# Will this change to a Trainium2 kernel pass its check?

The kernel runs 3 model parts in a row (loftr, wavlm, wan) on the 8 cores of one Trainium2 chip. It is written with Tile and Bass and kept as a source tree under src/, which a build step joins into one file. The check builds it, runs it in the instruction-level simulator with the race detector on, and compares the outputs with a reference. The source before the change passes.

## The change

~~~diff
--- a/src/common/stream.py
+++ b/src/common/stream.py
@@ -24,10 +24,10 @@
         lane.up(engine.dma_start(out=dst, in_=src), 16)
         lane.holds(holds, at=lane.n)
         return lane, lane.n
-    def halves(self, key, dst, w, parts=2):
+    def halves(self, key, dst, w, parts=2, only=None):
         src = weight_view(w)
         kt = src.shape[1]
-        for i in range(parts):
+        for i in range(parts) if only is None else [only]:
             rows = slice(i * kt // parts, (i + 1) * kt // parts)
             self.at[(*key, i)] = self.load(dst[:, rows, :], src[:, rows, :], dst)
 def weight_view(w):
--- a/src/loftr/front.py
+++ b/src/loftr/front.py
@@ -26,9 +26,9 @@
     s.small.up(nc.scalar.dma_start(out=t["l_bv"][0:1, :], in_=ins["loftr_b_v"].unsqueeze(0)), 16)
     s.small.holds(t["l_bias"], t["l_bv"], t["l_vrows"])
     s.rows.holds(t["l_vrows"])
-def later_loads(s, t, ins, names):
+def later_loads(s, t, ins, names, only=None):
     for name in names:
-        s.halves(("l", name), t["l_w" + name.lstrip("m")], ins["loftr_w_" + name])
+        s.halves(("l", name), t["l_w" + name.lstrip("m")], ins["loftr_w_" + name], only=only)
 def tokens_in(h, s, k, t):
     nc, pe, dve = h.nc, h.pe, h.dve
     bank = h.bank[0]
--- a/src/schedule.py
+++ b/src/schedule.py
@@ -43,13 +43,15 @@
     x.scatter((l["l_got"][:, :], l["l_send"][:, :]), pattern=ROWS)
     with s.block(h, "stream_loftr_o", gate=l["l_got"]):
         loftr_front.later_loads(s, l, ins, ("o",))
+        loftr_front.later_loads(s, l, ins, ("mup",), only=0)
     loftr.queries(h, k, l)
     loftr.prefix(h, k, l)
     x.scatter((l["l_pab"][:, :], l["l_pre"][:, :]), pattern=ROWS)
     loftr.inside(h, k, l)
     wan.mem_columns(h, k, n)
     with s.block(h, "stream_wavlm", gate=l["l_pab"], small=[s.late, s.bias]):
-        loftr_front.later_loads(s, l, ins, ("mup", "mdown"))
+        loftr_front.later_loads(s, l, ins, ("mup",), only=1)
+        loftr_front.later_loads(s, l, ins, ("mdown",))
         wavlm_loads.bias_loads(s.bias, nc.sync, w, ins)
         wavlm_loads.loads(s, w, ins, ("k", "v", "q"))
         wavlm_loads.small_loads(h, s.late, nc.sync, k, w, ins)
@@ -58,12 +60,14 @@
     loftr.feed_forward(h, k, l)
     with s.block(h, "stream_wavlm_o"):
         wavlm_loads.loads(s, w, ins, ("o",))
+        wan_loads.slot_columns(h, s, n, ins)
     wavlm.project(h, s, k, w, l["l_y"], l["l_y"][:, :, 0:NA])
     window(x, w)
     loftr.rows_out(h, k, l)
     wan.keep_warm(h, k, 10)
+    wavlm.attention(h, k, w)
     wavlm.vector_table(h, k, w)
-    wavlm.attention(h, k, w, l["l_y"], l["l_y"][:, :, 0:NA])
+    wavlm.close_attention(h, k, w, l["l_y"], l["l_y"][:, :, 0:NA])
     with s.block(h, "stream_mod", gate=w["w_vn"], small=[s.late]):
         wan_loads.late_small(h, s.late, nc.sync, n, ins)
         wan_loads.mod_columns(s, n, ins, 0)
@@ -74,9 +78,8 @@
     wan.modulation(h, k, n)
     x.gather((n["n_modg"][:, :].rearrange("p (r c) -> p r c", r=8), n["n_msend"][:, :]), stream="mod")
     y0.send(x, l["l_ynat"], w["w_xg1"][:, :, :, :])
-    with s.block(h, "stream_slots", gate=w["w_xg1"]):
-        wan_loads.slot_columns(h, s, n, ins)
-        wan_loads.square(s, n, ins, "cq", range(0, 1))
+    with s.block(h, "stream_cq0", gate=w["w_xg1"]):
+        wan_loads.square(s, n, ins, "cq", range(0, 2))
     wavlm.feed_forward(h, k, w)
     x.scatter(*((flat(w[f"w_parts{c}"]), flat(w[f"w_part{c}"])) for c in range(2)))
     wan.rope_tables(h, k, n)
@@ -84,14 +87,14 @@
     wan.fold(h, n, range(0, 3))
     wan.keep_warm(h, k, 8)
     with s.block(h, "stream_cq2", gate=w["w_parts1"]):
-        wan_loads.square(s, n, ins, "cq", range(1, 2))
+        wan_loads.square(s, n, ins, "cq", range(2, 4))
     wavlm.finish(h, k, w)
     wan.input_norm(h, k, n, w)
     x.gather((flat(n["n_ng"]), flat3(n["n_wn"])))
     wan.fold(h, n, range(3, 6))
     wan.keep_warm(h, k, 12)
-    with s.block(h, "stream_cq3", gate=n["n_ng"]):
-        wan_loads.square(s, n, ins, "cq", range(2, 4))
+    with s.block(h, "stream_o", gate=n["n_ng"]):
+        wan_loads.square(s, n, ins, "o", range(0, 3))
     wan.queries_keys(h, k, n)
     x.gather((n["n_sg"][:, :], n["n_srow"][:, :]), pattern="R p f -> S (R p) f")
     x.after(n["n_sg"][:, :])
@@ -101,7 +104,8 @@
     wan.keep_warm(h, k, 6, bank=5)
     x.settle("quiet")
     with s.block(h, "stream_co", gate=n["n_sg"]):
-        wan_loads.square(s, n, ins, "o", range(0, 4))
+        wan_loads.square(s, n, ins, "o", range(3, 4))
+        wan_loads.square(s, n, ins, "co", range(0, 3))
     wan.self_attention(h, k, n)
     x.scatter((flat(n["n_recv"]), flat(n["n_send"])))
     wan.normal_keys(h, k, n)
@@ -110,7 +114,7 @@
     wan.zeros(h, n)
     wavlm.rows_out(h, k, w)
     with s.block(h, "stream_last", gate=n["n_recv"]):
-        wan_loads.square(s, n, ins, "co", range(0, 4))
+        wan_loads.square(s, n, ins, "co", range(3, 4))
     wan.token_stages(h, k, n, w)
     with s.block(h, "stream_ffn"):
         wan_loads.feed_forward(s, n, ins)
--- a/src/wavlm/close.py
+++ b/src/wavlm/close.py
@@ -15,8 +15,6 @@
     nc, pe, act, dve = h.nc, h.pe, h.act, h.dve
     bank = h.bank[2]
     matmul.bias_cols(nc, bank[:, 0:384], t["w_bias"][:, 3, :], k["pick64"], 6, N)
-    pe.wait(act, act.n)
-    pe.wait(dve, dve.n)
     done = pe.up(matmul.weight_cols(nc, bank, t["w_wo"], t["w_mixT"], range(KT), 6, N))
     dve.wait(pe, done)
     x1 = dve.up(nc.vector.tensor_tensor(t["w_x1"][:, :, :], bank[:, 0:384].rearrange("p (k n) -> p k n", n=N), x, ALU.add))
--- a/src/wavlm/layer.py
+++ b/src/wavlm/layer.py
@@ -21,16 +21,20 @@
         h.nc.gpsimd.memset(k["rows2"][:, :], 0.0)
         h.pool.up(h.nc.gpsimd.memset(t["w_qbd"][:, :, :, :], 0.0))
         h.pool.holds(t["w_qbd"], k["rows2"])
-def attention(h, k, t, src, view):
+def attention(h, k, t):
     with h.section("wavlm_attend"):
-        used = [*h.bank[0:5], *h.bank[6:8]]
         attend.window_attention(h, k, t)
+        h.pe.holds(*_names(t, "kg", "qbd", "pos", "p", "vn", "pT"), k["ident"], k["flip"], *h.bank[0:5])
+        h.act.holds(*_names(t, "p", "pT", "neg", "sum", "mixT"), *h.bank[0:5])
+        h.dve.holds(*_names(t, "p", "pT", "neg", "sum", "mixT"), *h.bank[0:5])
+def close_attention(h, k, t, src, view):
+    with h.section("wavlm_close"):
+        used = [h.bank[2], *h.bank[6:8]]
         close.project(h, k, t, view)
         h.table(GELU)
-        h.pe.holds(*_names(t, "kg", "qbd", "pos", "p", "vn", "pT", "mixT", "wo", "bias", "x1b", "sq"), *used)
-        h.pe.holds(*(k[n] for n in ("ident", "flip", "pick64", "ones")))
-        h.act.holds(*_names(t, "p", "pT", "neg", "sum", "mixT", "x1", "x1b", "c", "sq", "rs", "n"), k["vecs2"], *used)
-        h.dve.holds(*_names(t, "p", "pT", "neg", "sum", "mixT", "x1", "c", "rs", "n"), src, k["vecs2"], *used)
+        h.pe.holds(*_names(t, "mixT", "wo", "bias", "x1b", "sq"), k["pick64"], k["ones"], k["ident"], *used)
+        h.act.holds(*_names(t, "x1", "x1b", "c", "sq", "rs", "n"), k["vecs2"], *used)
+        h.dve.holds(*_names(t, "x1", "c", "rs", "n"), src, k["vecs2"], *used)
 def feed_forward(h, k, t):
     with h.section("wavlm_ffn"):
         bias = k["vecs2"][:, B_UP : B_UP + FF_TILES]
~~~

## Review

The change moves weight loads earlier, splits attention into two parts and drops two waits before the output projection. This look reads src/schedule.py from the top: in which order do the blocks, gates and layer calls stand before the change?

~~~text
$ cat -n src/schedule.py | sed -n '1,80p'
1	from src.common import consts
2	from src.common.arena import Arena, BF16
3	from src.common.exchange import ROWS, Exchange
4	from src.common.lanes import Hands, Lane
5	from src.common.root import Rows
6	from src.common.stream import Stream
7	from src.loftr import front as loftr_front
8	from src.loftr import layer as loftr
9	from src.loftr import plan as loftr_plan
10	from src.loftr.config import NA, NB
11	from src.wan import layer as wan
12	from src.wan import loads as wan_loads
13	from src.wan import plan as wan_plan
14	from src.wavlm import layer as wavlm
15	from src.wavlm import plan as wavlm_plan
16	from src.wavlm import qkv as wavlm_loads
17	from src.wavlm.exchange import window
18	def flat(t, pattern="p a b c -> p a (b c)"):
19	    return t[:, :, :, :].rearrange(pattern)
20	def flat3(t):
21	    return t[:, :, :].rearrange("p a b -> p (a b)")
22	def run(tc, ins, outs):
23	    nc = tc.nc
24	    arena = Arena(nc)
25	    h = Hands(tc)
26	    s = Stream(tc)
27	    x = Exchange(tc)
28	    s.small, s.rows, s.late, s.bias = (Lane(tc, None, n) for n in ("small", "rows", "late", "bias"))
29	    k = arena.plan(consts.ROWS)
30	    l, w, n = arena.plan(loftr_plan.ROWS), arena.plan(wavlm_plan.ROWS), arena.plan(wan_plan.ROWS)
31	    ins = {name: v[:] for name, v in ins.items()}
32	    ins["table"] = nc.inline_tensor(consts.table_data(), name="table_in")[:, :]
33	    ins["percore"] = nc.inline_tensor(consts.per_core_data().reshape(8 * 128, consts.PER_CORE), name="percore_in")[:, :]
34	    y0, y1 = Rows(nc, "y0_all", NA + NB, BF16), Rows(nc, "y1_all", NA, BF16)
35	    loftr.opening(h, s, k, l, ins)
36	    with s.block(h, "stream_loftr", small=[s.late, s.bias]):
37	        wan_loads.mem_rows(s, n, ins)
38	        wan_loads.cross_columns(s, n, ins)
39	        wan_loads.bias_rows(s.late, nc.sync, n, ins)
40	        for rows in (y0, y1):
41	            rows.clear(s.bias, nc.sync, k["zero"])
42	    wavlm.zeros(h, k, w)
43	    x.scatter((l["l_got"][:, :], l["l_send"][:, :]), pattern=ROWS)
44	    with s.block(h, "stream_loftr_o", gate=l["l_got"]):
45	        loftr_front.later_loads(s, l, ins, ("o",))
46	    loftr.queries(h, k, l)
47	    loftr.prefix(h, k, l)
48	    x.scatter((l["l_pab"][:, :], l["l_pre"][:, :]), pattern=ROWS)
49	    loftr.inside(h, k, l)
50	    wan.mem_columns(h, k, n)
51	    with s.block(h, "stream_wavlm", gate=l["l_pab"], small=[s.late, s.bias]):
52	        loftr_front.later_loads(s, l, ins, ("mup", "mdown"))
53	        wavlm_loads.bias_loads(s.bias, nc.sync, w, ins)
54	        wavlm_loads.loads(s, w, ins, ("k", "v", "q"))
55	        wavlm_loads.small_loads(h, s.late, nc.sync, k, w, ins)
56	        wan_loads.vector_rows(h, s.late, nc.sync, k["rows2"], ins)
57	    loftr.closing(h, k, l, n)
58	    loftr.feed_forward(h, k, l)
59	    with s.block(h, "stream_wavlm_o"):
60	        wavlm_loads.loads(s, w, ins, ("o",))
61	    wavlm.project(h, s, k, w, l["l_y"], l["l_y"][:, :, 0:NA])
62	    window(x, w)
63	    loftr.rows_out(h, k, l)
64	    wan.keep_warm(h, k, 10)
65	    wavlm.vector_table(h, k, w)
66	    wavlm.attention(h, k, w, l["l_y"], l["l_y"][:, :, 0:NA])
67	    with s.block(h, "stream_mod", gate=w["w_vn"], small=[s.late]):
68	        wan_loads.late_small(h, s.late, nc.sync, n, ins)
69	        wan_loads.mod_columns(s, n, ins, 0)
70	        wan_loads.mod_columns(s, n, ins, 1)
71	        wavlm_loads.ffn_loads(s, w, ins)
72	    x.gather(*((flat(w[f"w_xg{c}"]), flat3(w[f"w_nb{c}"])) for c in range(2)))
73	    wan.cond(h, k, n)
74	    wan.modulation(h, k, n)
75	    x.gather((n["n_modg"][:, :].rearrange("p (r c) -> p r c", r=8), n["n_msend"][:, :]), stream="mod")
76	    y0.send(x, l["l_ynat"], w["w_xg1"][:, :, :, :])
77	    with s.block(h, "stream_slots", gate=w["w_xg1"]):
78	        wan_loads.slot_columns(h, s, n, ins)
79	        wan_loads.square(s, n, ins, "cq", range(0, 1))
80	    wavlm.feed_forward(h, k, w)
~~~

The order up to line 80 is shown. Next question: which blocks and calls follow line 80 in src/schedule.py?

~~~text
$ cat -n src/schedule.py | sed -n '80,140p'
80	    wavlm.feed_forward(h, k, w)
81	    x.scatter(*((flat(w[f"w_parts{c}"]), flat(w[f"w_part{c}"])) for c in range(2)))
82	    wan.rope_tables(h, k, n)
83	    wan.spread(h, k, n)
84	    wan.fold(h, n, range(0, 3))
85	    wan.keep_warm(h, k, 8)
86	    with s.block(h, "stream_cq2", gate=w["w_parts1"]):
87	        wan_loads.square(s, n, ins, "cq", range(1, 2))
88	    wavlm.finish(h, k, w)
89	    wan.input_norm(h, k, n, w)
90	    x.gather((flat(n["n_ng"]), flat3(n["n_wn"])))
91	    wan.fold(h, n, range(3, 6))
92	    wan.keep_warm(h, k, 12)
93	    with s.block(h, "stream_cq3", gate=n["n_ng"]):
94	        wan_loads.square(s, n, ins, "cq", range(2, 4))
95	    wan.queries_keys(h, k, n)
96	    x.gather((n["n_sg"][:, :], n["n_srow"][:, :]), pattern="R p f -> S (R p) f")
97	    x.after(n["n_sg"][:, :])
98	    x.gather((n["n_kv2g"][:, :, :, :, :].rearrange("p t a r c -> p (t a) r c"), flat(n["n_kvs2"], "p t a c -> p (t a) c")),
99	             pattern="R p j c -> S p j R c", stream="quiet")
100	    wan.values_rope(h, k, n)
101	    wan.keep_warm(h, k, 6, bank=5)
102	    x.settle("quiet")
103	    with s.block(h, "stream_co", gate=n["n_sg"]):
104	        wan_loads.square(s, n, ins, "o", range(0, 4))
105	    wan.self_attention(h, k, n)
106	    x.scatter((flat(n["n_recv"]), flat(n["n_send"])))
107	    wan.normal_keys(h, k, n)
108	    wan.turn_keys(h, k, n)
109	    wan.keep_warm(h, k, 3)
110	    wan.zeros(h, n)
111	    wavlm.rows_out(h, k, w)
112	    with s.block(h, "stream_last", gate=n["n_recv"]):
113	        wan_loads.square(s, n, ins, "co", range(0, 4))
114	    wan.token_stages(h, k, n, w)
115	    with s.block(h, "stream_ffn"):
116	        wan_loads.feed_forward(s, n, ins)
117	    x.gather(*((flat(n[f"n_hg{c}"]), flat3(n[f"n_h3{c}"])) for c in range(4)))
118	    y1.send(x, w["w_ynat"], n["n_hg3"][:, :, :, :])
119	    gate = nc.sync.keepalive_nop([nc.sync.lower_ap(n["n_hg3"][:, :, :, :])])
120	    with tc.issue_after(gate.ins):
121	        y0.store(nc.sync, outs[0][0 : 8 * NA, :], 0, NA)
122	        y0.store(nc.sync, outs[0][8 * NA :, :], NA, NB)
123	        y1.store(nc.sync, outs[1][:, :])
124	    wan.keep_warm(h, k, 10)
125	    x.settle()
126	    wan.feed_forward(h, k, n)
127	    x.scatter(*((flat(n[f"n_parts{c}"]), flat(n[f"n_part{c}"])) for c in range(4)))
128	    wan.finish(h, k, n)
129	    yall = [n[f"n_yall{b}"] for b in range(2)]
130	    x.direct([y[:, :, :] for y in yall], lambda rank: [(y[:, rank, :], n[f"n_ynat{b}"][:, :]) for b, y in enumerate(yall)],
131	             lambda rank: [0], "root")
132	    x.finish()
133	    for b, y in enumerate(yall):
134	        dst = outs[2][:, b * 768 : b * 768 + 768].rearrange("(r p) f -> p r f", p=NA)
135	        (nc.sync, nc.scalar)[b].dma_start(out=dst, in_=y[:, :, :])
~~~

Lines 81 to 135 of src/schedule.py list the later blocks. Next question: what do section, up, holds and wait do in src/common/lanes.py?

~~~text
$ cat -n src/common/lanes.py | sed -n '1,80p'
1	from contextlib import contextmanager
2	LN_EXP, GELU = "natural_log_exp_and_others", "gelu_apprx_tanh_and_others"
3	class Lane:
4	    def __init__(self, tc, engine, name):
5	        self.e, self.sem, self.n, self.held = engine, tc.alloc_semaphore(name), 0, []
6	    def up(self, ins, by=1):
7	        ins.then_inc(self.sem, by)
8	        self.n += by
9	        return self.n
10	    def then(self, ins):
11	        self.wait(self, self.up(ins))
12	        return self.n
13	    def wait(self, lane, count):
14	        if count:
15	            self.e.wait_ge(lane.sem, count)
16	    def holds(self, *tensors, at=None):
17	        self.held.append((at, [t[:] for t in tensors]))
18	class Hands:
19	    def __init__(self, tc):
20	        self.tc, self.nc = tc, tc.nc
21	        nc = tc.nc
22	        self.pe, self.act, self.dve, self.pool = (
23	            Lane(tc, e, n) for e, n in ((nc.tensor, "pe"), (nc.scalar, "act"), (nc.vector, "dve"), (nc.gpsimd, "pool"))
24	        )
25	        self.sp = Lane(tc, nc.sync, "sp")
26	        self.lanes = [self.pe, self.act, self.dve, self.pool, self.sp]
27	        self._me = {}
28	        self.bank = [nc.alloc_psum_tensor(f"bank{i}", [128, 512]) for i in range(8)]
29	    def me(self, engine):
30	        key = str(engine.engine)
31	        if key not in self._me:
32	            self._me[key] = engine.partition_id()
33	        return self._me[key]
34	    def table(self, name):
35	        self.nc.scalar.preload_act_table_set(name)
36	    @contextmanager
37	    def section(self, name, extra=()):
38	        done = {}
39	        lanes = [*self.lanes, *extra]
40	        for lane in lanes:
41	            lane.n, lane.held = 0, []
42	        with self.tc.tile_critical(name=name, done=done):
43	            yield
44	            for lane in lanes:
45	                assert lane.n or not lane.held, f"{name}: {lane.sem} holds tensors but never counts"
46	                if lane.n:
47	                    done[(lane.sem, lane.n)] = []
48	                for at, tensors in lane.held:
49	                    done.setdefault((lane.sem, at or lane.n), []).extend(tensors)
~~~

Lines 36 to 49 of src/common/lanes.py answer: section resets each lane's n to 0, opens tile_critical, and hands over a done map from (semaphore, count) to held tensors. So the two dropped waits name counts that a new section starts at 0. Hazards so far: the split's order on w_mixT, and early loads into shared bytes. Next question: where does src/wan/plan.py place the cq, o, co, slot and modulation weights?

~~~text
$ cat -n src/wan/plan.py | sed -n '1,80p'
1	from src.common.arena import BF16, F32
2	ROWS = [
3	    ("n_wmod", [128, 12, 1152], BF16, "W1", 36864),
4	    *((f"n_wo{q}", [128, 3, 1536], BF16, "W1", 9216 * q) for q in range(4)),
5	    *((f"n_wcq{q}", [128, 3, 1536], BF16, "W1", 36864 + 9216 * q) for q in range(4)),
6	    *((f"n_wco{q}", [128, 3, 1536], BF16, "W2", 9216 * q) for q in range(4)),
7	    ("n_wup", [128, 12, 560], BF16, "W1", 0),
8	    ("n_wdown", [112, 5, 1536], BF16, "W1", 13440),
9	    *((f"n_hg{c}", [128, 8, 3, 64], BF16, "W1", 36864 + 3072 * c) for c in range(4)),
10	    *((f"n_part{c}", [128, 8, 3, 64], BF16, "W1", 49152 + 3072 * c) for c in range(4)),
11	    *((f"n_parts{c}", [128, 8, 3, 64], BF16, "W1", 61440 + 3072 * c) for c in range(4)),
12	    ("n_raw", [128, 12, 3, 256], BF16, "W1", 0),
13	    ("n_wckv", [128, 12, 384], BF16, "WM", 18432),
14	    ("n_wf", [128, 6, 6, 128], BF16, "WF", 0),
15	    ("n_mem", [128, 2, 1536], BF16, "W2", 36864),
16	    ("n_memT", [128, 12, 256], BF16, "W2", 27648),
17	    ("n_junk", [128, 1536], BF16, "AC", 33472),
18	    ("n_junk32", [128, 2, 3, 128], F32, "W2", 30720),
19	    ("n_kvs2", [128, 2, 2, 192], BF16, "W1", 18432),
20	    ("n_kv2g", [128, 2, 2, 8, 192], BF16, "WM", 0),
21	    ("n_k2T", [128, 12, 256], BF16, "WM", 12288),
22	    ("n_modg", [128, 72], F32, "CK", 15456),
23	    ("n_mods", [128, 72], F32, "CK", 15744),
24	    ("n_sc", [128, 12], BF16, "CK", 16032),
25	    ("n_mod0", [128, 12], BF16, "CK", 16064),
26	    ("n_bslot", [128, 8], F32, "CK", 16096),
27	    ("n_btmp", [128, 6], F32, "CK", 16320),
28	    ("n_msend", [128, 9], F32, "CK", 16160),
29	    ("n_gg", [128, 12], F32, "CK", 16224),
30	    ("n_r2", [128, 2], F32, "CK", 16288),
31	    ("n_bias", [12, 4, 128], BF16, "CK", 7264),
32	    ("n_bckv", [1, 384], BF16, "CK", 5152),
33	    ("n_wn", [128, 6, 64], BF16, "AC", 29888),
34	    ("n_ng", [128, 8, 6, 64], BF16, "W2", 18432),
35	    ("n_csn", [128, 12, 64], BF16, "W1", 64512),
36	    ("n_dup", [128, 12, 128], BF16, "W2", 24576),
37	    ("n_cs", [128, 2, 768], BF16, "WM", 24576),
38	    ("n_kq", [128, 1792], BF16, "AC", 0),
39	    ("n_rot", [128, 1792], BF16, "AC", 3584),
40	    ("n_sqr", [128, 2, 512], BF16, "AC", 7168),
41	    ("n_t1", [128, 2, 512], BF16, "AC", 9216),
42	    ("n_t2", [128, 2, 512], BF16, "AC", 33472),
43	    ("n_rk", [128, 512], F32, "AC", 11264),
44	    ("n_p", [128, 3, 512], BF16, "AC", 13312),
45	    ("n_v", [128, 4, 256], BF16, "AC", 16384),
46	    ("n_pT", [128, 4, 768], BF16, "WM", 18432),
47	    ("n_srow", [1, 1024], BF16, "AC", 25280),
48	    ("n_sg", [8, 1024], BF16, "AC", 31424),
49	    ("n_neg", [128, 6], F32, "AC", 23296),
50	    ("n_tot", [128, 6], F32, "AC", 23328),
51	    ("n_rq", [128, 6], F32, "AC", 23360),
52	    ("n_send", [128, 8, 2, 64], BF16, "AC", 18432),
53	    ("n_recv", [128, 8, 2, 64], BF16, "AC", 20480),
54	    ("n_mixB", [128, 4, 64], BF16, "AC", 22784),
55	    ("n_x2", [128, 12, 64], F32, "W2", 36864),
56	    ("n_x2b", [128, 12, 64], BF16, "W2", 39936),
57	    ("n_x3", [128, 12, 64], F32, "W2", 41472),
58	    ("n_x3b", [128, 12, 64], BF16, "W2", 44544),
59	    ("n_q2p", [128, 6, 4, 64], BF16, "AC", 0),
60	    ("n_p2", [128, 6, 256], BF16, "AC", 3072),
61	    ("n_pT2", [128, 12, 128], BF16, "AC", 6144),
62	    ("n_cmix", [128, 12, 64], BF16, "AC", 9216),
63	    ("n_c", [128, 12, 64], F32, "AC", 10752),
64	    ("n_sq", [128, 12, 64], BF16, "AC", 13824),
65	    ("n_n", [128, 12, 64], BF16, "AC", 15360),
66	    *((f"n_h3{c}", [128, 3, 64], BF16, "AC", 16896 + 384 * c) for c in range(4)),
67	    ("n_rs", [128, 64], F32, "AC", 22528),
68	    ("n_hid", [112, 5, 512], BF16, "WM", 18432),
69	    ("n_y", [128, 12, 64], BF16, "AC", 0),
70	    ("n_ynat0", [64, 768], BF16, "AC", 3072),
71	    ("n_ynat1", [64, 768], BF16, "AC", 4608),
72	    ("n_yall0", [64, 8, 768], BF16, "WM", 0),
73	    ("n_yall1", [64, 8, 768], BF16, "AC", 6144),
74	]
~~~

src/wan/plan.py puts n_kvs2 at W1 18432, which is n_wo2's start (9216*2), and n_dup and n_ng inside n_wco2 (W2 18432 to 27648). This look reads src/wan/loads.py: which tiles do slot_columns and square load?

~~~text
$ cat -n src/wan/loads.py | sed -n '1,80p'
1	from concourse import bass
2	from src.common.stream import weight_view
3	from src.wan.config import B_MOD, B_SLOT, B_UP, COND, G_CK, G_CQ, G_SLOT
4	def slots(me):
5	    return (me // 2) * 3 + (me % 2) * 2, (me // 2) * 3 + 1
6	def vector_rows(h, lane, engine, rows, ins):
7	    lane.holds(rows)
8	    def up(dst, src):
9	        lane.up(engine.dma_start(out=dst, in_=src), 16)
10	    def lines(name):
11	        return ins["wan_" + name].rearrange("(n p) -> n p", p=128)
12	    up(rows[COND : COND + 12, :], ins["wan_cond"].rearrange("o (n p) -> (o n) p", p=128))
13	    up(rows[B_MOD : B_MOD + 9, :], lines("b_mod"))
14	    heads = slots(h.me(engine))
15	    for i, name in enumerate(("b_q", "b_k", "b_v")):
16	        for j in range(2):
17	            up(rows[B_SLOT + 2 * i + j : B_SLOT + 2 * i + j + 1, :], lines(name)[bass.ds(heads[j], 1), :])
18	    for i, name in enumerate(("g_qn", "g_kn")):
19	        for j in range(2):
20	            up(rows[G_SLOT + 2 * i + j : G_SLOT + 2 * i + j + 1, :], lines(name)[bass.ds(heads[j], 1), :])
21	    up(rows[G_CQ : G_CQ + 12, :], lines("g_cqn"))
22	    up(rows[G_CK : G_CK + 12, :], lines("g_ckn"))
23	    up(rows[B_UP : B_UP + 5, 0:112], ins["wan_b_up"].rearrange("(n p) -> n p", p=112))
24	def mem_rows(s, t, ins):
25	    s.halves(("n", "mem"), t["n_mem"], ins["wan_mem"], parts=1)
26	def cross_columns(s, t, ins):
27	    for i, name in enumerate(("w_ck", "w_cv")):
28	        s.load(t["n_wckv"][:, :, i * 192 : i * 192 + 192], weight_view(ins["wan_" + name]), t["n_wckv"])
29	def mod_columns(s, t, ins, part):
30	    src = weight_view(ins["wan_w_mod"])
31	    rows = slice(6 * part, 6 * part + 6)
32	    s.load(t["n_wmod"][:, rows, :], src[:, rows, :], t["n_wmod"])
33	def slot_columns(h, s, t, ins):
34	    me = h.me(h.nc.sync)
35	    first = (me // 2) * 3 + me % 2
36	    for i, name in enumerate(("w_q", "w_k", "w_v")):
37	        s.load(t["n_raw"][:, :, i, :], weight_view(ins["wan_" + name])[:, :, bass.ds(first * 128, 256)], t["n_raw"])
38	def square(s, t, ins, name, parts):
39	    src = weight_view(ins["wan_w_" + name])
40	    for q in parts:
41	        s.load(t[f"n_w{name}{q}"][:, :, :], src[:, 3 * q : 3 * q + 3, :], t[f"n_w{name}{q}"])
42	def feed_forward(s, t, ins):
43	    s.load(t["n_wup"][:, :, :], weight_view(ins["wan_w_up"]), t["n_wup"])
44	    s.load(t["n_wdown"][:, :, :], ins["wan_w_down"].rearrange("(k p) n -> p k n", p=112), t["n_wdown"])
45	def bias_rows(lane, engine, t, ins):
46	    for i, name in enumerate(("b_ck", "b_cv")):
47	        lane.up(engine.dma_start(out=t["n_bckv"][0:1, i * 192 : i * 192 + 192], in_=ins["wan_" + name].unsqueeze(0)), 16)
48	    lane.holds(t["n_bckv"])
49	def late_small(h, lane, engine, t, ins):
50	    for i, name in enumerate(("b_o", "b_cq", "b_co", "b_down")):
51	        lane.up(engine.dma_start(out=t["n_bias"][:, i, :], in_=ins["wan_" + name].rearrange("(n p) -> n p", p=128)), 16)
52	    half = h.me(engine) % 2
53	    for i, name in enumerate(("cos", "sin")):
54	        src = ins["wan_" + name].rearrange("(a p) d -> p a d", p=128)
55	        lane.up(engine.dma_start(out=t["n_csn"][:, i * 6 : i * 6 + 4, :], in_=src), 16)
56	        lane.up(engine.dma_start(out=t["n_csn"][:, i * 6 + 4 : i * 6 + 6, :], in_=src[:, bass.ds(half * 2, 2), :]), 16)
57	    lane.holds(t["n_bias"], t["n_csn"])
~~~

src/wan/loads.py lines 33 to 43 answer: slot_columns fills n_raw, square fills n_w tiles by quarter. Next question: where are n_kvs2, n_dup, n_ng, n_raw, n_csn, n_junk32 and n_memT used?

~~~text
$ grep -rnE 'n_kvs2|n_dup|n_ng\b|n_raw|n_csn|n_junk32|n_memT|"(kvs2|dup|ng|raw|csn|junk32|memT)"' src
src/wan/layer.py:25:        h.pe.holds(*_names(t, "mem", "memT"), k["ident"], *h.bank[0:3])
src/wan/layer.py:26:        h.act.holds(t["n_memT"], h.bank[1])
src/wan/layer.py:27:        h.dve.holds(t["n_memT"], h.bank[0], h.bank[2])
src/wan/layer.py:42:        h.pe.holds(*_names(t, "raw", "mod0"), h.bank[5])
src/wan/layer.py:47:        h.act.holds(*_names(t, "raw", "mods", "junk32"))
src/wan/layer.py:48:        h.dve.holds(*_names(t, "raw", "mods", "wf", "junk32"))
src/wan/layer.py:52:        h.pe.holds(t["n_dup"], k["ident"], *h.bank[4:6])
src/wan/layer.py:54:        h.dve.holds(*_names(t, "csn", "dup", "cs"), h.bank[4])
src/wan/layer.py:64:        h.pe.holds(*_names(t, "ng", "wf", "sqr"), k["cols"], *h.bank[0:6])
src/wan/layer.py:75:        h.pe.holds(*_names(t, "ng", "wf", "kq"), k["swap"], *h.bank[0:4], *h.bank[6:8])
src/wan/crosskv.py:19:        have = lane.up(copy(t["n_memT"][:, b * 4 : b * 4 + 4, :], view.rearrange("p (k r) -> p k r", r=256)))
src/wan/crosskv.py:28:            ins = nc.tensor.matmul(out, lhsT=t["n_memT"][:, kk, tt * 128 : tt * 128 + 128], rhs=t["n_wckv"][:, kk, :], start=False, stop=kk == 11)
src/wan/crosskv.py:36:        lane.holds(t["n_kvs2"], at=lane.up(copy(t["n_kvs2"][:, tt, :, :], bank[:, 0:384].rearrange("p (a c) -> p a c", a=2))))
src/wan/rope.py:6:    out = t["n_dup"][:, :, :].rearrange("p a (i u) -> p a i u", u=2)
src/wan/rope.py:7:    dup = dve.up(nc.vector.tensor_copy(out, t["n_csn"][:, :, :].unsqueeze(3).to_broadcast([128, 12, 64, 2])))
src/wan/rope.py:12:            ins = nc.tensor.transpose(view[:, i * 128 : i * 128 + 128], t["n_dup"][:, b * 6 + i, :], k["ident"][:, :])
src/wan/plan.py:12:    ("n_raw", [128, 12, 3, 256], BF16, "W1", 0),
src/wan/plan.py:16:    ("n_memT", [128, 12, 256], BF16, "W2", 27648),
src/wan/plan.py:18:    ("n_junk32", [128, 2, 3, 128], F32, "W2", 30720),
src/wan/plan.py:19:    ("n_kvs2", [128, 2, 2, 192], BF16, "W1", 18432),
src/wan/plan.py:34:    ("n_ng", [128, 8, 6, 64], BF16, "W2", 18432),
src/wan/plan.py:35:    ("n_csn", [128, 12, 64], BF16, "W1", 64512),
src/wan/plan.py:36:    ("n_dup", [128, 12, 128], BF16, "W2", 24576),
src/wan/mod.py:36:                bank[:, i : i + 1], lhsT=t["n_raw"][:, kk, i // 2, (i % 2) * 128 : (i % 2) * 128 + 128],
src/wan/mod.py:59:            low = t["n_raw"][:, 6 + kk, :, bass.ds(at[0], 128)]
src/wan/mod.py:60:            top = t["n_raw"][:, kk, :, bass.ds(at[1], 128)]
src/wan/mod.py:61:            tmp = t["n_junk32"][:, slot, :, :]
src/wan/loads.py:37:        s.load(t["n_raw"][:, :, i, :], weight_view(ins["wan_" + name])[:, :, bass.ds(first * 128, 256)], t["n_raw"])
src/wan/loads.py:55:        lane.up(engine.dma_start(out=t["n_csn"][:, i * 6 : i * 6 + 4, :], in_=src), 16)
src/wan/loads.py:56:        lane.up(engine.dma_start(out=t["n_csn"][:, i * 6 + 4 : i * 6 + 6, :], in_=src[:, bass.ds(half * 2, 2), :]), 16)
src/wan/loads.py:57:    lane.holds(t["n_bias"], t["n_csn"])
src/wan/qkv.py:8:    ng, wf = t["n_ng"], t["n_wf"]
src/wan/qkv.py:60:                    out, lhsT=t["n_ng"][:, r, kk, :], rhs=t["n_wf"][:, kk, VA : VA + 2, :], start=kk == 0, stop=kk == 5,
src/schedule.py:90:    x.gather((flat(n["n_ng"]), flat3(n["n_wn"])))
src/schedule.py:93:    with s.block(h, "stream_cq3", gate=n["n_ng"]):
src/schedule.py:98:    x.gather((n["n_kv2g"][:, :, :, :, :].rearrange("p t a r c -> p (t a) r c"), flat(n["n_kvs2"], "p t a c -> p (t a) c")),
src/loftr/layer.py:69:        h.pe.holds(*_names(t, "mix", "mixT", "x1b", "sq", "wo", "bias"), n["n_memT"], n["n_wckv"], n["n_bckv"], *h.bank[1:6])
~~~

Line 36 of src/wan/crosskv.py writes n_kvs2 and line 98 of src/schedule.py sends it, after the changed stream_o loads n_wo2, whose bytes start at the same W1 18432. Next question: which code in lib/concourse reports a read of bytes that another tensor has taken or that are unwritten?

~~~text
$ grep -rnE 'overwritten|stale|clobber|uninitiali|unwritten|never written|belongs to|other tensor|another tensor' lib/concourse
(library or docs, not printed)
~~~

lib/concourse/timeline_sim.py line 176 names a flag check_uninitialized_reads that is on by default. The open question is whether a read of bytes now owned by another tensor is reported: do the pages in docs say what a read of overwritten hand-placed bytes does?

~~~text
$ grep -rnE 'uninitiali[sz]ed|placed by hand|alloc_sbuf_tensor_at|same bytes|share bytes|NaN|poison|another tensor|other tensor' docs
(library or docs, not printed)
~~~

The grep pointed to docs/trainium-docs/programming-models/02-tile.md, lines 62 to 64 on pool tiles that share bytes, and line 154 on aliases, which alloc_sbuf_tensor_at put on common bytes under different names. Next question: what do lines 146 to 175 there say on done and on reads of a tensor after its alias was written?

~~~text
$ cat -n docs/trainium-docs/programming-models/02-tile.md | sed -n '146,175p'
(library or docs, not printed)
~~~

Line 154 of 02-tile.md, on sections with done=, says that for two tensors it counts as aliases Tile orders the accesses as it does overlapping ones to a single tensor, in code that is not part of a section's body and where a body is entered or left; how a later read counts stays open. Next question: which lines of lib/concourse/bass_interp_rust.pyi describe how a read of SBUF finds its bytes unwritten or written through another tensor?

~~~text
$ grep -rnE 'initiali|memref|writer|arena|taint|shadow|stamp' lib/concourse/bass_interp_rust.pyi
(library or docs, not printed)
~~~

The grep pointed to lib/concourse/bass_interp_rust.pyi line 443, a per-byte last-writer tracker, and lines 1163 to 1166, where mem_tensor, an access for the host, raises on an arena tile if a different tile has since written part of its bytes. Next question: what do lines 440 to 496 say the tracker checks at a read?

~~~text
$ cat -n lib/concourse/bass_interp_rust.pyi | sed -n '440,496p'
(library or docs, not printed)
~~~

Lines 461 to 465 answer: with check_uninitialized_reads on, its default, a read raises if its bytes are unwritten or their last write went through a different tensor; the flag is off for a run that does not test data values. Next question: do lines 7 to 44 of src/common/exchange.py place the n_kvs2 send at the call's own position, and what holds its source until then?

~~~text
$ cat -n src/common/exchange.py | sed -n '7,46p'
7	    def __init__(self, tc):
8	        self.tc, self.last, self.open, self.taken = tc, None, {}, 0
9	    def settle(self, stream=None):
10	        if stream in self.open:
11	            cc, slot, count, sources, _ = self.open.pop(stream)
12	            cc.wait_inc(slot, count, acquire_for_writing=sources, block_collective=True)
13	    def _take(self, slots, stream):
14	        self.settle(stream)
15	        self.taken += slots
16	        for other in [o for o, sends in self.open.items() if self.taken - sends[-1] > RING]:
17	            self.settle(other)
18	    def _sends(self, pairs, stream=None, **how):
19	        tc = self.tc
20	        with ExitStack() as stack:
21	            if self.last is not None:
22	                stack.enter_context(tc.issue_after(self.last))
23	            self._take(len(pairs) + 1, stream)
24	            outs = [dst for dst, _ in pairs]
25	            cc = stack.enter_context(tc.collective(replica_groups=ALL, shared_outs=outs, sems=len(pairs) + 1, stream=stream))
26	            *slots, sent = cc.sems
27	            incs = [
28	                cc.remote_dma_broadcast_einops(dst, src, remote_sem=got, local_sem=sent, **how)
29	                for got, (dst, src) in zip(slots, pairs)
30	            ]
31	            for got, inc, (dst, _) in zip(slots, incs, pairs):
32	                cc.wait_inc(got, inc, acquire=[dst])
33	            own = tc.nc.gpsimd.remote_dma_broadcast_local_sem_inc * len(pairs)
34	            self.open[stream] = (cc, sent, own, [src for _, src in pairs], self.taken - len(pairs) - 1)
35	            self.last = cc.last_trigger.ins
36	    def gather(self, *pairs, pattern=GATHER, stream=None):
37	        self._sends(pairs, stream=stream, repeat=pattern)
38	    def scatter(self, *pairs, pattern=SCATTER):
39	        self._sends(pairs, rearrange=pattern)
40	    def after(self, arrived):
41	        pool = self.tc.nc.gpsimd
42	        with self.tc.issue_after(self.last):
43	            gate = pool.keepalive_nop([pool.lower_ap(arrived)])
44	        self.last = gate.ins
45	    def direct(self, outs, parcels, targets, stream):
46	        tc = self.tc
~~~

Those lines answer: lines 26 to 28 of src/common/exchange.py issue the broadcast from the source where gather stands, line 34 keeps the source open until settle, and src/wan/crosskv.py line 36 wrote n_kvs2. The line on issue_after shows no wait that puts this send ahead of stream_o. The question is whether the check reports the early n_wo2 load at the n_kvs2 send.

## Verdict

1. The change loads o quarters 0 to 2 in stream_o, after the n_ng gather and before queries_keys. Before, all four stood in stream_co, after x.settle("quiet") on line 102 of src/schedule.py.
2. src/wan/plan.py: n_wo2 begins at W1 9216*2 = 18432, and n_kvs2 begins at W1 18432. src/wan/crosskv.py line 36 writes n_kvs2; src/schedule.py line 98 sends it.
3. Before, settle on exchange.py line 12 released the source for writing before the load. Now the load precedes the send. So the send likely finds n_wo2's bytes.
4. bass_interp_rust.pyi lines 461 to 465: with check_uninitialized_reads on, its default, a read raises on bytes that are unwritten or that a different tensor wrote last. So likely a bad read, not finite wrong values.
5. Split attention: lanes.py line 41 restarts counts, so the dropped waits name 0; w_mixT is held by scalar and vector and read in a later section, wavlm_close, which Tile orders (02-tile.md line 153).
6. Early co: n_wco2 covers n_ng and n_dup, used by qkv.py and rope.py before stream_co.
7. Open: l_wup half 0 against sync blocking; it weighs little.

Forecast: bad read.

## The check

~~~text
tile_stack_loftr_wavlm_wan.py: 40 modules, 2027 lines
E   concourse.bass_interp.WorkerFailure: Worker process crashed during simulation: 1 (exit code 1), 2 (exit code 1), 3 (exit code 1), 4 (exit code 1), 5 (exit code 1), 6 (exit code 1), 7 (exit code 1), 8 (exit code 1)
E   Worker 1 raised RuntimeError: Attempt to read data for sbuf tensor timed_kernel/n_kvs2_218 (id: 131) accessed memory that's potentially conflicting with
E     - timed_kernel/n_wo2_187 (debug: Some(OpDebugInfo(OpDebugInfoData { op_name: None, tensorizer_id: None, filename: Some("tile_stack_loftr_wavlm_wan.py"), lineno: Some(25), bass_funcname: Some("common_arena__Arena.place"), kernel_name: Some("test_tile_stack_loftr_wavlm_wan:timed_kernel"), 
E    [len(self.mem_ids) = 188]
E   caused by RuntimeError: in instruction I-3693: OpDebugInfo(OpDebugInfoData { op_name: None, tensorizer_id: None, filename: Some("tile_stack_loftr_wavlm_wan.py"), lineno: Some(87), bass_funcname: Some("common_exchange__Exchange._sends"), kernel_name: Some("test_tile_stack_loftr_wavlm_wan:timed_kernel"), 
E   (The other workers' errors are in this exception's `raised`, and on stderr.)
1 failed
~~~

## Finding the cause

The output answers: the read of n_kvs2 in Exchange._sends met bytes last written by n_wo2, as the verdict said. Quarter 3 at W1 27648 might be loaded early in its place. Next question: which lines of src name the tiles l_wo, n_wo and n_wco, so that taking the quarters as 0, 1, 3 and then 2 can be judged?

~~~text
$ grep -rnE 'n_wo|n_wco|n_w\{|l_wo|"wo"|wo\{|"o", range|"co", range|f"w' src
src/wan/tokens.py:10:    return lambda k: t[f"n_w{name}{k // 3}"][:, k % 3, :]
src/wan/tokens.py:34:    pe.holds(*(t[f"n_wo{q}"] for q in range(4)), t["n_recv"], at=done[1])
src/wan/plan.py:4:    *((f"n_wo{q}", [128, 3, 1536], BF16, "W1", 9216 * q) for q in range(4)),
src/wan/plan.py:6:    *((f"n_wco{q}", [128, 3, 1536], BF16, "W2", 9216 * q) for q in range(4)),
src/wan/loads.py:41:        s.load(t[f"n_w{name}{q}"][:, :, :], src[:, 3 * q : 3 * q + 3, :], t[f"n_w{name}{q}"])
src/wavlm/layer.py:35:        h.pe.holds(*_names(t, "mixT", "wo", "bias", "x1b", "sq"), k["pick64"], k["ones"], k["ident"], *used)
src/wavlm/close.py:27:        act.holds(t[f"w_nb{c}"], at=act.up(nc.scalar.copy(t[f"w_nb{c}"][:, :, :], t["w_n"][:, 3 * c : 3 * c + 3, :])))
src/wavlm/plan.py:28:    *((f"w_nb{c}", [128, 3, 64], BF16, "AC", 34496 + 384 * c) for c in range(2)),
src/wavlm/plan.py:30:    *((f"w_xg{c}", [128, 8, 3, 64], BF16, "W2", 3072 * c) for c in range(2)),
src/wavlm/plan.py:31:    *((f"w_part{c}", [128, 8, 3, 64], BF16, "W2", 6144 + 3072 * c) for c in range(2)),
src/wavlm/plan.py:32:    *((f"w_parts{c}", [128, 8, 3, 64], BF16, "W2", 12288 + 3072 * c) for c in range(2)),
src/schedule.py:76:    x.gather(*((flat(w[f"w_xg{c}"]), flat3(w[f"w_nb{c}"])) for c in range(2)))
src/schedule.py:84:    x.scatter(*((flat(w[f"w_parts{c}"]), flat(w[f"w_part{c}"])) for c in range(2)))
src/schedule.py:97:        wan_loads.square(s, n, ins, "o", range(0, 3))
src/schedule.py:107:        wan_loads.square(s, n, ins, "o", range(3, 4))
src/schedule.py:108:        wan_loads.square(s, n, ins, "co", range(0, 3))
src/schedule.py:117:        wan_loads.square(s, n, ins, "co", range(3, 4))
src/loftr/layer.py:69:        h.pe.holds(*_names(t, "mix", "mixT", "x1b", "sq", "wo", "bias"), n["n_memT"], n["n_wckv"], n["n_bckv"], *h.bank[1:6])
src/loftr/close.py:11:    done = pe.up(matmul.weight_cols(nc, h.bank[5], t["l_wo"], t["l_mixT"], range(KT), 6, N))
src/loftr/plan.py:6:    ("l_wo", [128, 6, 768], BF16, "W1", 27648),
~~~

The grep answers: l_wo is read in src/loftr/close.py line 11, in the loftr part, and src/wan/tokens.py holds the four n_wo quarters together at line 34; lines 97 and 107 of src/schedule.py load them. The question is whether quarter 3 in stream_o, with quarter 2 back behind the quiet settle, passes.

The message names a read of n_kvs2 that met bytes last written through n_wo2, in an instruction from Exchange._sends. src/wan/plan.py places both at W1 18432 (9216*2 for n_wo2). src/wan/crosskv.py line 36 writes n_kvs2, and the quiet gather of src/schedule.py sends it after queries_keys. The changed line 97 loads o quarters 0 to 2 in stream_o, ahead of that gather, so n_wo2 replaced the keys and values before the send read them. Before the change, quarter 2 was loaded in stream_co, after x.settle("quiet") had released the source. Quarter 3, at W1 27648, starts 9216 bytes higher and shares no byte with n_kvs2, so it can be the third early quarter, and quarter 2 can return to stream_co.

~~~diff
--- a/src/schedule.py
+++ b/src/schedule.py
@@ -94,7 +94,7 @@
     wan.fold(h, n, range(3, 6))
     wan.keep_warm(h, k, 12)
     with s.block(h, "stream_o", gate=n["n_ng"]):
-        wan_loads.square(s, n, ins, "o", range(0, 3))
+        wan_loads.square(s, n, ins, "o", (0, 1, 3))
     wan.queries_keys(h, k, n)
     x.gather((n["n_sg"][:, :], n["n_srow"][:, :]), pattern="R p f -> S (R p) f")
     x.after(n["n_sg"][:, :])
@@ -104,7 +104,7 @@
     wan.keep_warm(h, k, 6, bank=5)
     x.settle("quiet")
     with s.block(h, "stream_co", gate=n["n_sg"]):
-        wan_loads.square(s, n, ins, "o", range(3, 4))
+        wan_loads.square(s, n, ins, "o", range(2, 3))
         wan_loads.square(s, n, ins, "co", range(0, 3))
     wan.self_attention(h, k, n)
     x.scatter((flat(n["n_recv"]), flat(n["n_send"])))
~~~

The read of n_kvs2 should find its own bytes, since quarter 2 now loads after the quiet settle. The kernel likely passes; what remains open is whether another early load, such as co in stream_co, meets a tile that is still read.

~~~text
tile_stack_loftr_wavlm_wan.py: 40 modules, 2027 lines
Relative error of output 0 in the simulator: 3.018e-03
Relative error of output 1 in the simulator: 8.437e-03
Relative error of output 2 in the simulator: 8.072e-03
1 passed
~~~

The fix was run again with one part left out at a time (lines of the changed kernel):
- src/schedule.py:97: needed; without it: E   concourse.bass_interp.WorkerFailure: Worker process crashed during simulation: 1 (exit code 1), 2 (exit code 1), 3 (exit code 1), 4 (exit code 1), 5 (exit code 1), 6 (exit code 1), 7 (exit code 1)
- src/schedule.py:107: needed; without it: E   concourse.bass_interp.WorkerFailure: Worker process crashed during simulation: 1 (exit code 1), 2 (exit code 1), 3 (exit code 1), 4 (exit code 1), 5 (exit code 1), 6 (exit code 1), 7 (exit code 1)

## Why

In src/wan/plan.py, n_kvs2 and n_wo2 both begin at W1 18432. src/wan/crosskv.py line 36 fills n_kvs2, and a later x.gather in src/schedule.py sends it on the stream "quiet". The change moved the load of o quarter 2, which fills n_wo2, into stream_o, ahead of that gather. The changed kernel's run stopped at a read of n_kvs2 in Exchange._sends, reported as potentially conflicting with n_wo2. With quarter 3 in stream_o and quarter 2 back in stream_co, behind the settle, the run passed. Leaving out either edited line failed too, but each such version leaves one quarter unloaded and its printed output names no tile.

In these runs, loading a weight quarter onto the bytes of a buffer that was filled and still to be sent failed ahead of the send, and held behind the send and its settle.

Read before the verdict: src/schedule.py:1-80, src/schedule.py:80-140, src/common/lanes.py:1-80, src/wan/plan.py:1-80, src/wan/loads.py:1-80, docs/trainium-docs/programming-models/02-tile.md:146-175, lib/concourse/bass_interp_rust.pyi:440-496, src/common/exchange.py:7-46.
